# Will this change to a Trainium2 kernel pass its check?

The kernel runs 3 model parts in a row (electra, cnx2, lstm) on the 8 cores of one Trainium2 chip. It is written with Tile and Bass and kept as a source tree under src/, which a build step joins into one file. The check builds it, runs it in the instruction-level simulator with the race detector on, and compares the outputs with a reference. The source before the change passes.

## The change

~~~diff
--- a/src/common/stream.py
+++ b/src/common/stream.py
@@ -1,10 +1,9 @@
-from src.common.order import follow
 RING = 24
 class Stream:
     def __init__(self, kit):
         self.kit, self.turn = kit, 0
         self.ring = [kit.tc.alloc_semaphore(f"stream{i}") for i in range(RING)]
-    def load(self, queue, tile, parts, after=None):
+    def load(self, queue, tile, parts):
         if queue == "pool":
             for dst, src in parts:
                 self.kit.nc.gpsimd.dma_start(out=dst, in_=src)
@@ -12,14 +11,12 @@
         tc, engine = self.kit.tc, {"sp": self.kit.nc.sync, "act": self.kit.nc.scalar}[queue]
         sem = self.ring[self.turn % RING]
         self.turn += 1
-        with tc.tile_critical(name=f"load{self.turn}", done={(sem, 16 * len(parts)): [tile]}) as section:
+        with tc.tile_critical(name=f"load{self.turn}", done={(sem, 16 * len(parts)): [tile]}):
             for dst, src in parts:
                 engine.dma_start(out=dst, in_=src).then_inc(sem, 16)
-        if after is not None:
-            follow(self.kit, section, after.ins, "a load that should not run beside an exchange")
     def hold(self, sign):
         self.kit.nc.sync.dma_start(out=self.kit.held[:], in_=sign)
-    def run(self, loads, after=None):
+    def run(self, loads):
         for queue, tile, parts in loads:
-            self.load(queue, tile, parts, after)
+            self.load(queue, tile, parts)
 
--- a/src/electra/out.py
+++ b/src/electra/out.py
@@ -2,4 +2,6 @@
 def send(kit, ex):
     y0 = kit.y0
     ex.gather((kit.y0_d[FIRST:, :], y0[HALO : HALO + MAIN, :], "R p d -> S (R p) d"), (kit.y0_d[0:FIRST, :], y0[WINDOW:OWN, :], "R p d -> S (R p) d"))
+def store(kit):
+    kit.store(kit.outs[0], kit.y0_d)
 
--- a/src/lstm/load.py
+++ b/src/lstm/load.py
@@ -30,11 +30,8 @@
 def feed_forward(kit):
     one = kit.ins["lstm_w_mup"].rearrange("(r c) n -> c r n", c=CELLS)
     two = one[P:CELLS, :, :].rearrange("p (j h) n -> h p j n", h=2)
-    up = [(kit.w_mup[:, 2 * i : 2 * i + 2, :], one[0:P, 2 * i : 2 * i + 2, :]) for i in range(4)]
-    up += [(kit.w_mup[i * GROUP : (i + 1) * GROUP, 8:K, :], two[i]) for i in range(2)]
-    src = kit.ins["lstm_w_mdown"].rearrange("(k p) n -> p k n", p=P)
-    down = [(kit.w_mdown[:, :, i * 384 : (i + 1) * 384], src[:, :, i * 384 : (i + 1) * 384]) for i in range(4)]
-    return [("sp", kit.w_mup, [part]) for part in up] + [("sp", kit.w_mdown, [part]) for part in down]
+    up = [(kit.w_mup[:, 0:8, :], one[0:P])] + [(kit.w_mup[i * GROUP : (i + 1) * GROUP, 8:K, :], two[i]) for i in range(2)]
+    return [("sp", kit.w_mup, up), ("sp", kit.w_mdown, [(kit.w_mdown[:], kit.ins["lstm_w_mdown"].rearrange("(k p) n -> p k n", p=P))])]
 def residual(kit, c):
     src, dst = kit.y1_d[c.start : c.start + c.rows, :].rearrange("p (r c) -> p r c", c=CELLS)[:, rows(kit.pid % 4, 1), :], c.tile(kit, "x_cols")
     if not c.narrow:
--- a/src/lstm/pipeline.py
+++ b/src/lstm/pipeline.py
@@ -1,34 +1,32 @@
 from src.common import warm
 from src.common.order import follow
-from src.lstm import gates, leave, load, mlp, norm, project, step
+from src.lstm import gates, leave, mlp, norm, project, step
 from src.lstm.chunks import CHUNKS
 from src.lstm.config import FILL, STEPS
 GAPS = {
-    0: [("fill", 1, 0), ("load", 0), ("load", 1)], 1: [("fill", 1, 1), ("load", 2), ("load", 3)], 2: [("fill", 2, 0), ("prepare", 0), ("load", 4), ("load", 5)],
-    3: [("fill", 2, 1), ("prepare", 1), ("load", 6), ("old", 0, 0)], 4: [("project", 0), ("load", 7), ("old", 0, 1)],
-    5: [("fill", 3, 0), ("norm", 0), ("load", 8), ("old", 0, 2)], 6: [("turn", 0), ("fill", 3, 1), ("load", 9), ("old", 0, 3)],
-    7: [("up", 0), ("old", 1, 0)], 8: [("project", 1), ("down", 0, 0), ("old", 1, 1)], 9: [("down", 0, 1), ("down", 0, 2), ("norm", 1), ("old", 1, 2)],
-    10: [("turn", 1), ("total", 0), ("prepare", 2), ("prepare", 3), ("old", 1, 3)], 11: [("project", 2)],
+    0: [("fill", 1, 0)], 1: [("fill", 1, 1)], 2: [("fill", 2, 0), ("prepare", 0), ("old", 0)], 3: [("fill", 2, 1), ("prepare", 1), ("old", 1)],
+    4: [("project", 0), ("old", 2)], 5: [("fill", 3, 0), ("norm", 0), ("old", 3)], 6: [("turn", 0), ("fill", 3, 1)], 7: [("up", 0)],
+    8: [("project", 1), ("down", 0, 0)], 9: [("down", 0, 1), ("down", 0, 2), ("norm", 1)], 10: [("turn", 1), ("prepare", 2), ("prepare", 3)],
+    11: [("project", 2), ("up", 1)],
 }
 TAIL = [
-    ("project", 3), ("up", 1), ("store", 0), ("norm", 2), ("down", 1, 0), ("turn", 2), ("norm", 3), ("down", 1, 1), ("down", 1, 2), ("turn", 3), ("up", 2),
-    ("total", 1), ("down", 2, 0), ("down", 2, 1), ("down", 2, 2), ("up", 3), ("down", 3), ("store", 1), ("total", 2), ("total", 3), ("store", 2), ("store", 3),
+    ("project", 3), ("norm", 2), ("down", 1, 0), ("turn", 2), ("norm", 3), ("down", 1, 1), ("down", 1, 2), ("total", 0), ("turn", 3), ("up", 2),
+    ("down", 2, 0), ("down", 2, 1), ("down", 2, 2), ("up", 3), ("down", 3), ("total", 1), ("store", 0), ("total", 2), ("total", 3),
+    ("store", 1), ("store", 2), ("store", 3),
 ]
 class Pipeline:
-    def __init__(self, kit, work, psum, ex, stream):
-        self.kit, self.work, self.psum, self.ex, self.stream = kit, work, psum, ex, stream
+    def __init__(self, kit, work, psum, ex):
+        self.kit, self.work, self.psum, self.ex = kit, work, psum, ex
         self.gates, self.began = {}, None
     def fill(self, q, g):
         if q not in self.gates:
             self.gates[q] = gates.open_fill(self.psum)
         gates.fill(self.kit, self.gates[q], q, g)
-    def old(self, i, quarter):
-        out, src = self.kit.outs[i], (self.kit.y0_d, self.kit.y1_d)[i]
+    def old(self, quarter):
+        out, src = self.kit.outs[1], self.kit.y1_d
         rows = out.shape[0] // 4
         part = slice(quarter * rows, (quarter + 1) * rows)
         follow(self.kit, self.kit.store(out[part, :], src[part, :]).ins, self.began.ins, "no state is on its way")
-    def load(self, i):
-        self.stream.run([load.feed_forward(self.kit)[i]], after=self.began)
     def prepare(self, q):
         project.prepare(self.kit, self.psum, CHUNKS[q])
     def project(self, q):
--- a/src/schedule.py
+++ b/src/schedule.py
@@ -49,8 +49,8 @@
     attention.run(kit, work, psum)
     psum.use(one=[0, 1, 2, 3, 4, 5, 6])
     mix.send(kit, ex)
-    stream.hold(kit.mix_in[0:1, 0, 0:16])
-    stream.run(electra_load.last(kit) + cnx2_load.first(kit) + own)
+    stream.hold(kit.mix_out[0:1, 0, 0:16])
+    stream.run(electra_load.last(kit) + cnx2_load.first(kit) + own + lstm_load.back(kit, 2, 3))
     for c in columns[1:]:
         c.turn(psum)
     taps.build(kit, 0, range(3))
@@ -59,7 +59,7 @@
     ffn.up(kit, psum)
     taps.build(kit, 0, range(3, 6))
     ffn.down(kit, work, psum)
-    stream.run(cnx2_load.rest(kit))
+    stream.run(cnx2_load.rest(kit) + lstm_load.drive(kit, 0))
 def second_layer(kit, ex, work, psum, stream):
     nc = kit.nc
     psum.use(one=[0, 1, 2], sum=[3, 6], two=[4], small=[6])
@@ -69,6 +69,11 @@
         conv.run(half)
     for b in range(BLOCKS):
         send(kit, work, psum, ex, b, conv)
+        stream.hold(kit.tile(f"h_out{b}")[0:1, 5, 0:16])
+        if b == 0:
+            stream.run(lstm_load.drive(kit, 1, 2, 3) + lstm_load.projection(kit))
+        else:
+            electra_out.store(kit)
         if b == 0:
             enter.residual(kit, 0, kit.taken0, 0, WINDOW, masked=True)
             taps.build(kit, 1, range(2))
@@ -81,9 +86,10 @@
                 tables.vectors(kit, psum, n)
         warm.spin(kit, psum, 6)
         up.run(kit, work, psum, b)
-        stream.hold(kit.tile(f"hid{b}")[0:1, 0, 0:16])
-        stream.run(lstm_load.drive(kit, 2, 3) + lstm_load.projection(kit) if b else lstm_load.back(kit, 2, 3))
         down.partial(kit, work, psum, ex, b, None if b else lambda: electra_out.send(kit, ex))
+        if b == 0:
+            stream.hold(kit.y_out0[0:1, 0, 5, HALO : HALO + 16])
+            stream.run(lstm_load.feed_forward(kit))
         if b == 0:
             taps.build(kit, 1, range(3, 5))
             taps.build(kit, 1, range(5, 6), nc.scalar)
@@ -98,13 +104,10 @@
                 conv.run(half)
             else:
                 cnx2_out.turned(kit, ex, half)
-        if b == 0:
-            stream.hold(kit.u1[0:1, 5, 0:16])
-            stream.run(lstm_load.drive(kit, 0, 1))
     cnx2_out.rows(kit, psum, ex)
 def third_layer(kit, ex, work, psum, stream):
     psum.use(gates_a=[0, 1], gates_b=[2, 3], one=[4, 5, 6])
     for c in CHUNKS:
         stream.run(lstm_load.residual(kit, c))
-    Pipeline(kit, work, psum, ex, stream).run()
+    Pipeline(kit, work, psum, ex).run()
 
~~~

## Review

The diff moves loads, holds and stores inside src/schedule.py, drops the "after" order from Stream.load and moves the store of output 0 to electra_out.store. This read opens the hunks of src/schedule.py. Question: in what order do the holds, the loads and the compute stages stand there, and where are the pools and landings?

~~~text
$ cat -n src/schedule.py | sed -n '1,80p'
1	from concourse import bass, mybir
2	from src.common import consts, warm, zone
3	from src.common.arena import Arena
4	from src.common.exchange import Exchange
5	from src.common.kit import BF, Kit
6	from src.common.psum import Banks
7	from src.common.stream import Stream
8	from src.electra import attention, ffn, load as electra_load, mix, out as electra_out, plan as electra_plan, qkv
9	from src.cnx2 import down, enter, load as cnx2_load, out as cnx2_out, plan as cnx2_plan, taps, up
10	from src.cnx2.config import BLOCKS, HALO, HALVES, KD, MAIN, WINDOW
11	from src.cnx2.conv import Conv, send
12	from src.lstm import load as lstm_load, plan as lstm_plan, start, tables
13	from src.electra.config import HEAD, OWN
14	from src.lstm import gates
15	from src.lstm.chunks import CHUNKS, LANDING, PIECES
16	from src.lstm.config import DIM, KIN, TRAIL
17	from src.lstm.pipeline import Pipeline
18	ENGINES = {getattr(mybir.EngineType, x) for x in ("PE", "Activation", "DVE", "Pool", "SP")}
19	def run(tc, ins, outs):
20	    kit = Kit(tc, ins, outs)
21	    ex = Exchange(kit, 48)
22	    with tc.tile_pool(name="arena", bufs=1) as pool, tc.tile_pool(name="work", bufs=2) as work, tc.tile_pool(name="banks", bufs=1, space=bass.MemoryType.PSUM) as banks:
23	        kit.sb = Arena(pool, consts.buffers() + electra_plan.buffers() + cnx2_plan.buffers() + lstm_plan.buffers())
24	        psum = Banks(banks)
25	        zone.lay_out(kit, heads=HEAD, own=OWN, blocks=KD * MAIN, width=KD * WINDOW, trail=TRAIL)
26	        ex.landing("zone", "size_in0", "size_in1", "y1T_in")
27	        ex.landing(*[f"part_in{i}" for i in set(LANDING)], *[f"{name}{c.q}" for c in CHUNKS for name in ("o_in", "hT_in")])
28	        ex.landing_in_dram("y0_d", [640, 512], BF)
29	        ex.landing_in_dram("y1_d", [384, 768], BF)
30	        for c in CHUNKS[:-2]:
31	            ex.landing_in_dram(f"y2_d{c.q}", [c.rows, DIM], BF)
32	        with ex.open(), tc.manual_schedule(engines=ENGINES):
33	            stream = Stream(kit)
34	            first_layer(kit, ex, work, psum, stream)
35	            second_layer(kit, ex, work, psum, stream)
36	            third_layer(kit, ex, work, psum, stream)
37	def first_layer(kit, ex, work, psum, stream):
38	    stream.run(electra_load.first(kit))
39	    consts.build(kit)
40	    psum.use(one=[0, 1, 2, 3, 4, 5, 6])
41	    warm.spin(kit, psum, 8)
42	    columns = [electra_load.vectors(kit), cnx2_load.vectors(kit), lstm_load.vectors(kit)]
43	    stream.run(columns[0].loads("act"))
44	    everyones, own = lstm_load.small(kit)
45	    stream.run(columns[1].loads("pool") + columns[2].loads("pool"))
46	    stream.run(electra_load.own_rows(kit) + electra_load.rest(kit) + cnx2_load.gains(kit) + everyones + lstm_load.back(kit, 0, 1))
47	    qkv.run(kit, psum)
48	    psum.use(two=[0, 2], mix=[4], low=[6], high=[7])
49	    attention.run(kit, work, psum)
50	    psum.use(one=[0, 1, 2, 3, 4, 5, 6])
51	    mix.send(kit, ex)
52	    stream.hold(kit.mix_in[0:1, 0, 0:16])
53	    stream.run(electra_load.last(kit) + cnx2_load.first(kit) + own)
54	    for c in columns[1:]:
55	        c.turn(psum)
56	    taps.build(kit, 0, range(3))
57	    warm.spin(kit, psum, 6)
58	    mix.run(kit, work, psum)
59	    ffn.up(kit, psum)
60	    taps.build(kit, 0, range(3, 6))
61	    ffn.down(kit, work, psum)
62	    stream.run(cnx2_load.rest(kit))
63	def second_layer(kit, ex, work, psum, stream):
64	    nc = kit.nc
65	    psum.use(one=[0, 1, 2], sum=[3, 6], two=[4], small=[6])
66	    enter.run(kit, psum)
67	    conv = Conv(kit, psum, 0)
68	    for half in HALVES:
69	        conv.run(half)
70	    for b in range(BLOCKS):
71	        send(kit, work, psum, ex, b, conv)
72	        if b == 0:
73	            enter.residual(kit, 0, kit.taken0, 0, WINDOW, masked=True)
74	            taps.build(kit, 1, range(2))
75	            taps.build(kit, 1, range(2, 3), nc.scalar)
76	        else:
77	            down.keep_full(kit, 0, totals)
78	            enter.residual(kit, 1, [kit.x1_full[:, a, :] for a in range(KD)], HALO, MAIN)
79	            for n in PIECES:
80	                tables.build(kit, work, psum, n)
~~~

The read showed schedule.py up to line 80, with pools, Arena and landings at lines 22 to 31; it showed nothing on tile addresses. This read takes the rest of src/schedule.py. Question: what runs between the holds of hid and u1 and the third layer, and where does the pipeline begin?

~~~text
$ cat -n src/schedule.py | sed -n '80,140p'
80	                tables.build(kit, work, psum, n)
81	                tables.vectors(kit, psum, n)
82	        warm.spin(kit, psum, 6)
83	        up.run(kit, work, psum, b)
84	        stream.hold(kit.tile(f"hid{b}")[0:1, 0, 0:16])
85	        stream.run(lstm_load.drive(kit, 2, 3) + lstm_load.projection(kit) if b else lstm_load.back(kit, 2, 3))
86	        down.partial(kit, work, psum, ex, b, None if b else lambda: electra_out.send(kit, ex))
87	        if b == 0:
88	            taps.build(kit, 1, range(3, 5))
89	            taps.build(kit, 1, range(5, 6), nc.scalar)
90	            conv = Conv(kit, psum, 1)
91	        else:
92	            start.run(kit, psum)
93	            for k in range(KIN):
94	                gates.add_up(kit, k)
95	        warm.spin(kit, psum, 7)
96	        for half, totals in down.reduce(kit, psum, b):
97	            if b == 0:
98	                conv.run(half)
99	            else:
100	                cnx2_out.turned(kit, ex, half)
101	        if b == 0:
102	            stream.hold(kit.u1[0:1, 5, 0:16])
103	            stream.run(lstm_load.drive(kit, 0, 1))
104	    cnx2_out.rows(kit, psum, ex)
105	def third_layer(kit, ex, work, psum, stream):
106	    psum.use(gates_a=[0, 1], gates_b=[2, 3], one=[4, 5, 6])
107	    for c in CHUNKS:
108	        stream.run(lstm_load.residual(kit, c))
109	    Pipeline(kit, work, psum, ex, stream).run()
~~~

The second part of src/schedule.py named lstm_load.drive, back, projection and the diff feed_forward, but neither showed all their tiles. This read opens src/lstm/load.py, which the diff changes. Question: which tiles do these loads write, from which queues, and is src/lstm/load.py's feed_forward a list of nine or more entries indexed by ("load", i)?

~~~text
$ cat -n src/lstm/load.py | sed -n '1,60p'
1	from src.common.columns import Columns
2	from src.common.kit import P, rows
3	from src.lstm.config import CELLS, DIM, GROUP, GROUPS, K, THIRDS
4	def vectors(kit):
5	    cols = Columns(kit, "l")
6	    cols.add("b_mup", kit.ins["lstm_b_mup"])
7	    return cols
8	def mine(kit, gate):
9	    return rows(kit.pid * CELLS + gate * DIM, CELLS)
10	def small(kit):
11	    ins = kit.ins
12	    b_in = [(kit.b_in[:, g * CELLS : (g + 1) * CELLS], ins["lstm_b_in"][mine(kit, g)].unsqueeze(0)) for g in range(4)]
13	    norm = [(kit.norm8[:, i, :], ins[f"lstm_{name}"].rearrange("(r c) -> r c", r=8)) for i, name in enumerate(("g_m", "b_m", "b_mdown"))]
14	    whole = [(kit.h0, ins["lstm_h0"]), (kit.c0, ins["lstm_c0"]), (kit.l_b_o, ins["lstm_b_o"].unsqueeze(0))]
15	    return [("sp", tile, [(tile[:], src)]) for tile, src in whole] + [("sp", kit.norm8, norm)], [("sp", kit.b_in, b_in)]
16	def by_state(dst, w):
17	    low, high = slice(0, GROUP), slice(GROUP, P)
18	    one = w.rearrange("(r p t) n -> t p r n", r=8, t=GROUPS)
19	    two = w.rearrange("(j h p t) n -> h t p j n", j=4, h=2, t=GROUPS)
20	    return [(dst[low, 0:8, :], one[0]), (dst[high, 0:8, :], one[1]), (dst[low, 8:K, :], two[0, 2]), (dst[high, 8:K, :], two[1, 2])]
21	def gate_matrix(kit, name, gates, arrange):
22	    w, dst = kit.ins[f"lstm_{name}"], kit.tile(name)
23	    return [("sp", dst, arrange(dst[:, :, g * CELLS : (g + 1) * CELLS], w[:, mine(kit, g)])) for g in gates]
24	def drive(kit, *gates):
25	    return gate_matrix(kit, "w_in", gates, lambda dst, w: [(dst, w.rearrange("(k p) n -> p k n", p=P))])
26	def back(kit, *gates):
27	    return gate_matrix(kit, "w_back", gates, by_state)
28	def projection(kit):
29	    return [("sp", kit.l_w_o, by_state(kit.l_w_o[:], kit.ins["lstm_w_o"]))]
30	def feed_forward(kit):
31	    one = kit.ins["lstm_w_mup"].rearrange("(r c) n -> c r n", c=CELLS)
32	    two = one[P:CELLS, :, :].rearrange("p (j h) n -> h p j n", h=2)
33	    up = [(kit.w_mup[:, 2 * i : 2 * i + 2, :], one[0:P, 2 * i : 2 * i + 2, :]) for i in range(4)]
34	    up += [(kit.w_mup[i * GROUP : (i + 1) * GROUP, 8:K, :], two[i]) for i in range(2)]
35	    src = kit.ins["lstm_w_mdown"].rearrange("(k p) n -> p k n", p=P)
36	    down = [(kit.w_mdown[:, :, i * 384 : (i + 1) * 384], src[:, :, i * 384 : (i + 1) * 384]) for i in range(4)]
37	    return [("sp", kit.w_mup, [part]) for part in up] + [("sp", kit.w_mdown, [part]) for part in down]
38	def residual(kit, c):
39	    src, dst = kit.y1_d[c.start : c.start + c.rows, :].rearrange("p (r c) -> p r c", c=CELLS)[:, rows(kit.pid % 4, 1), :], c.tile(kit, "x_cols")
40	    if not c.narrow:
41	        return [("sp", dst, [(dst[0 : c.rows, :], src)])]
42	    n = CELLS // THIRDS
43	    return [("sp", dst, [(dst[j * c.rows : (j + 1) * c.rows, 0:n], src[:, :, j * n : (j + 1) * n]) for j in range(THIRDS)])]
~~~

The two reads showed ten single-part feed_forward entries, all on queue "sp" for w_mup and w_mdown, matching ("load", 0) to ("load", 9); drive writes w_in, back w_back, projection l_w_o. The diff loads them earlier. Hazards: shared bytes, a lost order against exchanges, ring semaphores. This grep follows the tile names. Question: where are they placed?

~~~text
$ grep -rnE 'w_mup|w_mdown|w_in\b|w_back|l_w_o|mix_out|h_out|y_out0|"hid|u1\b' src
src/electra/mix.py:5:    ex.scatter((kit.mix_in[:], kit.mix_out[:], "R e S t -> S e R t"))
src/electra/plan.py:27:        Buffer("mix_out", [HEAD, 8, OWN], BF, "attend", "mix"),
src/electra/attention.py:52:    nc, out = kit.nc, kit.mix_out
src/cnx2/down.py:22:        nc.scalar.copy(plain[:, a, :], product(kit, psum, b, kit.tile(f"hid{b}"), a, "one"))
src/cnx2/grn.py:4:    nc, hid, scaled = kit.nc, kit.tile(f"hid{b}"), kit.tile(f"scaled{b}")
src/cnx2/plan.py:26:            Buffer(f"h_out{b}", [P, KD, MAIN], BF, f"conv{b}", f"up{b}"),
src/cnx2/plan.py:27:            Buffer(f"hid{b}", [P, KH, ROWS], BF, f"up{b}", f"down{b}"),
src/cnx2/conv.py:16:    nc, out = kit.nc, kit.tile(f"h_out{b}")
src/cnx2/up.py:4:    nc, w, hid, squares = kit.nc, kit.tile(f"c_w_up{b}"), kit.tile(f"hid{b}"), kit.tile(f"squares{b}")
src/schedule.py:84:        stream.hold(kit.tile(f"hid{b}")[0:1, 0, 0:16])
src/schedule.py:102:            stream.hold(kit.u1[0:1, 5, 0:16])
src/common/shards.py:15:    out["lstm_w_mup"] = (None, CORES)
src/common/shards.py:17:    out["lstm_w_mdown"] = (CORES, None)
src/lstm/gates.py:5:    kit.nc.vector.tensor_tensor(kit.w_in[:, k, :], kit.w_in[:, k, :], kit.w_in[:, KIN + k, :], ALU.add)
src/lstm/gates.py:14:                out.rearrange("p (r w) -> p r w", r=2), lhsT=gate_columns(kit.w_in[:, k, :], g, t), rhs=x[:, 2 * q : 2 * q + 2, k, :],
src/lstm/gates.py:26:                tiles[g][:, lo : lo + BATCH], lhsT=gate_columns(kit.w_back[:, k, :], g, t), rhs=state, start=False, stop=k == K - 1, skip_group_check=True
src/lstm/mlp.py:10:            nc.tensor.matmul(out, lhsT=kit.w_mup[:, k, m * P : (m + 1) * P], rhs=h[:, :, k, :], start=k == 0, stop=k == K - 1)
src/lstm/mlp.py:16:        nc.tensor.matmul(ps[0 : c.rows, :], lhsT=hid[:, k, :], rhs=kit.w_mdown[:, k, n * WIDTH : (n + 1) * WIDTH], start=k == 0, stop=k == KH - 1)
src/lstm/mlp.py:29:                nc.tensor.matmul(ps[n * BATCH : (n + 1) * BATCH, 0:half], lhsT=hid[:, k, :], rhs=kit.w_mdown[:, k, lo : lo + half], start=k == 0, stop=k == KH - 1)
src/lstm/project.py:25:            nc.tensor.matmul(ps[band(i), width], lhsT=kit.trail[:, step, at : at + BATCH], rhs=kit.l_w_o[:, k, cols], start=k == 0, stop=k == K - 1)
src/lstm/plan.py:9:        Buffer("w_back", [P, K, GATES], BF, "start", "steps"),
src/lstm/plan.py:10:        Buffer("w_in", [P, K, GATES], BF, "start", "steps"),
src/lstm/plan.py:17:        Buffer("l_w_o", [P, K, CELLS], BF, "enter", "tail"),
src/lstm/plan.py:19:        Buffer("w_mup", [P, K, HID], BF, "enter", "tail"),
src/lstm/plan.py:20:        Buffer("w_mdown", [P, KH, DIM], BF, "enter", "tail"),
src/lstm/load.py:25:    return gate_matrix(kit, "w_in", gates, lambda dst, w: [(dst, w.rearrange("(k p) n -> p k n", p=P))])
src/lstm/load.py:27:    return gate_matrix(kit, "w_back", gates, by_state)
src/lstm/load.py:29:    return [("sp", kit.l_w_o, by_state(kit.l_w_o[:], kit.ins["lstm_w_o"]))]
src/lstm/load.py:31:    one = kit.ins["lstm_w_mup"].rearrange("(r c) n -> c r n", c=CELLS)
src/lstm/load.py:33:    up = [(kit.w_mup[:, 2 * i : 2 * i + 2, :], one[0:P, 2 * i : 2 * i + 2, :]) for i in range(4)]
src/lstm/load.py:34:    up += [(kit.w_mup[i * GROUP : (i + 1) * GROUP, 8:K, :], two[i]) for i in range(2)]
src/lstm/load.py:35:    src = kit.ins["lstm_w_mdown"].rearrange("(k p) n -> p k n", p=P)
src/lstm/load.py:36:    down = [(kit.w_mdown[:, :, i * 384 : (i + 1) * 384], src[:, :, i * 384 : (i + 1) * 384]) for i in range(4)]
src/lstm/load.py:37:    return [("sp", kit.w_mup, [part]) for part in up] + [("sp", kit.w_mdown, [part]) for part in down]
~~~

The grep placed w_in and w_back (src/lstm/plan.py lines 9, 10) from "start" and l_w_o, w_mup, w_mdown from "enter" to "tail". It did not show sharers. Hazards: bytes, ring counts, y1_d stores beside exchanges, and part_in, since the diff moves ("total", 0) after down 1 and ("total", 1) after down 2 and 3. This read follows LANDING from schedule.py lines 15 and 27. Question: which chunks share a part_in?

~~~text
$ cat -n src/lstm/chunks.py | sed -n '1,40p'
1	from src.lstm.config import BATCH
2	class Chunk:
3	    def __init__(self, q, first, steps):
4	        self.q, self.first, self.steps = q, first, steps
5	        self.rows = steps * BATCH
6	        self.piece = self.rows // 8
7	        self.start = first * BATCH
8	    def parts(self, kit):
9	        return kit.tile(f"part_in{LANDING[self.q]}")[0 : self.rows, :]
10	    @property
11	    def narrow(self):
12	        return self.rows == BATCH
13	    def tile(self, kit, name):
14	        return kit.tile(f"{name}{self.q}")
15	CHUNKS = [Chunk(q, first, steps) for q, (first, steps) in enumerate(((0, 4), (4, 4), (8, 3), (11, 1)))]
16	LANDING = (0, 1, 2, 0)
17	PIECES = sorted({c.piece for c in CHUNKS})
~~~

The landing of part_in comes from src/schedule.py line 27; which chunks share one is answered by src/lstm/chunks.py. The diff's src/lstm/pipeline.py imports leave. Question: does leave in src/lstm/leave.py read the part_in landing in total, and where does its gather land?

~~~text
$ cat -n src/lstm/leave.py | sed -n '1,50p'
1	from src.common.kit import ALU, F32, P
2	from src.lstm import tables
3	from src.lstm.chunks import CHUNKS
4	from src.lstm.config import CELLS, DIM
5	def landing(kit, c):
6	    if c is CHUNKS[-1]:
7	        return kit.y1T_in[0 : c.rows].rearrange("p r a t -> p (r a t)")[:, 0:DIM]
8	    return kit.part_in1[0 : c.rows, :] if c is CHUNKS[-2] else c.tile(kit, "y2_d")
9	def total(kit, psum, ex, c):
10	    nc, parts, y2 = kit.nc, c.parts(kit), c.tile(kit, "y2_")
11	    ps = psum.tile([P, 512], F32, name="y2_ps", tag="one")
12	    out = ps[0 : c.rows, 0:CELLS]
13	    nc.tensor.matmul(out, lhsT=kit.tile(f"pick{c.piece}")[:], rhs=kit.norm8[:, 2, :], start=True, stop=False)
14	    for r in range(8):
15	        nc.tensor.matmul(out, lhsT=tables.columns_of(kit, c.piece, r), rhs=parts[:, r * CELLS : (r + 1) * CELLS], start=False, stop=r == 7)
16	    nc.vector.tensor_tensor(y2[:], out, c.tile(kit, "o_in")[:], ALU.add)
17	    ex.gather((landing(kit, c), y2[:], "R (g i) c -> S (R i) (g c)", dict(i=c.piece)))
18	def store(kit, c):
19	    kit.store(kit.outs[2][c.start : c.start + c.rows, :], landing(kit, c))
~~~

Both answers: LANDING is (0, 1, 2, 0), so chunks 0 and 3 share part_in0; and total reads parts, while the gather of chunk 2's total lands in part_in1, chunk 1's parts. Each core's read must precede other cores' writes. This follows ex.gather from src/lstm/leave.py line 17 to Exchange, imported at src/schedule.py line 4. Question: does a send wait for the receivers to have read?

~~~text
$ cat -n src/common/exchange.py | sed -n '1,80p'
1	from contextlib import contextmanager
2	from src.common.kit import CORES
3	GROUP = [list(range(CORES))]
4	class Exchange:
5	    def __init__(self, kit, sems):
6	        self.kit, self.count, self.landings, self.cc = kit, sems, [], None
7	    def landing(self, *names):
8	        self.landings += [self.kit.sb[name] for name in names]
9	    def landing_in_dram(self, name, shape, dtype):
10	        self.kit.t[name] = self.kit.nc.dram_tensor(name, shape, dtype, addr_space="Shared")[:, :]
11	        self.landings.append(self.kit.t[name])
12	    @contextmanager
13	    def open(self):
14	        with self.kit.tc.collective(replica_groups=GROUP, shared_outs=[x[:] for x in self.landings], sems=self.count) as cc:
15	            self.cc, self.free = cc, list(cc.sems)
16	            yield
17	    def _send(self, parts, form):
18	        sem, total = self.free.pop(0), 0
19	        for out, src, pattern, *sizes in parts:
20	            total += self.cc.remote_dma_broadcast_einops(out, src, remote_sem=sem, sizes=sizes[0] if sizes else None, **{form: pattern})
21	        self.cc.wait_inc(sem, total, acquire=[part[0] for part in parts])
22	    def gather(self, *parts):
23	        self._send(parts, "repeat")
24	    def scatter(self, *parts):
25	        self._send(parts, "rearrange")
~~~

Beside the exchange protocol stands the order of sends in the diff's GAPS and TAIL, run by src/lstm/pipeline.py. Question: in the present source, which stages of Pipeline call an exchange, and in what order does TAIL run total, down, turn and store?

~~~text
$ cat -n src/lstm/pipeline.py | sed -n '12,90p'
12	}
13	TAIL = [
14	    ("project", 3), ("up", 1), ("store", 0), ("norm", 2), ("down", 1, 0), ("turn", 2), ("norm", 3), ("down", 1, 1), ("down", 1, 2), ("turn", 3), ("up", 2),
15	    ("total", 1), ("down", 2, 0), ("down", 2, 1), ("down", 2, 2), ("up", 3), ("down", 3), ("store", 1), ("total", 2), ("total", 3), ("store", 2), ("store", 3),
16	]
17	class Pipeline:
18	    def __init__(self, kit, work, psum, ex, stream):
19	        self.kit, self.work, self.psum, self.ex, self.stream = kit, work, psum, ex, stream
20	        self.gates, self.began = {}, None
21	    def fill(self, q, g):
22	        if q not in self.gates:
23	            self.gates[q] = gates.open_fill(self.psum)
24	        gates.fill(self.kit, self.gates[q], q, g)
25	    def old(self, i, quarter):
26	        out, src = self.kit.outs[i], (self.kit.y0_d, self.kit.y1_d)[i]
27	        rows = out.shape[0] // 4
28	        part = slice(quarter * rows, (quarter + 1) * rows)
29	        follow(self.kit, self.kit.store(out[part, :], src[part, :]).ins, self.began.ins, "no state is on its way")
30	    def load(self, i):
31	        self.stream.run([load.feed_forward(self.kit)[i]], after=self.began)
32	    def prepare(self, q):
33	        project.prepare(self.kit, self.psum, CHUNKS[q])
34	    def project(self, q):
35	        project.run(self.kit, self.psum, self.ex, CHUNKS[q])
36	    def norm(self, q):
37	        norm.run(self.kit, self.work, self.psum, CHUNKS[q])
38	    def turn(self, q):
39	        norm.turned(self.kit, self.psum, self.ex, CHUNKS[q])
40	    def up(self, q):
41	        mlp.up(self.kit, self.psum, CHUNKS[q])
42	    def down(self, q, *third):
43	        (mlp.down if third else mlp.down_at_once)(self.kit, self.psum, self.ex, CHUNKS[q], *third)
44	    def total(self, q):
45	        leave.total(self.kit, self.psum, self.ex, CHUNKS[q])
46	    def store(self, q):
47	        leave.store(self.kit, CHUNKS[q])
48	    def run(self):
49	        warm.spin(self.kit, self.psum, 10)
50	        for g in range(2):
51	            self.fill(0, g)
52	        for i in range(STEPS):
53	            self.began = step.run(self.kit, self.work, self.ex, self.gates[i // FILL], i)
54	            self.emit(GAPS[i])
55	        self.emit(TAIL)
56	    def emit(self, items):
57	        for name, *args in items:
58	            getattr(self, name)(*args)
~~~

Answer: _send in src/common/exchange.py lines 17 to 21 issues the broadcast, then wait_inc on its own semaphore; nothing there waits for a receiver's read. In the new tail, total 2 can follow a peer's down 2, which now precedes that peer's total 1. Following cc.wait_inc from line 21: where in lib/concourse do wait_inc and the send stand?

~~~text
$ grep -rnE 'def (wait_inc|remote_dma_broadcast_einops|remote_dma_broadcast|collective)|acquire\b.*(list|=)|class .*Collective' lib/concourse
(library or docs, not printed)
~~~

The grep hit users of wait_inc in lib/concourse/kernels/custom_comms and one stream subclass of TileCollectiveContext at quad_alltoall.py line 736; it did not show the engine or whether the wait blocks. The docs may state it for the same call in src/common/exchange.py line 21. Question: does wait_inc hold its engine?

~~~text
$ grep -rnE 'wait_inc|TileCollectiveContext|remote_dma_broadcast_einops' docs
(library or docs, not printed)
~~~

The docs pointed to 02-tile.md lines 120, 319, 328 and 329 and to gpsimd sends. They did not show whether wait_inc holds its engine. Following TileCollectiveContext from line 319, this grep seeks its definition. Question: where is wait_inc defined?

~~~text
$ grep -rnE 'def wait_inc|class TileCollectiveContext|wait_inc.{0,60}(engine|Pool|gpsimd|GpSimd|block|later|reader|consumer)' lib/concourse
(library or docs, not printed)
~~~

The grep pointed to lib/concourse/tile.py line 603 for the class and line 727 for wait_inc, and to a block_collective option at open_sends.py line 656, so a default wait likely does not hold the send engine. This read opens the definition that src/common/exchange.py line 21 calls without that option. Question: which engines wait by default, and does a later send wait?

~~~text
$ cat -n lib/concourse/tile.py | sed -n '724,803p'
(library or docs, not printed)
~~~

Answer: by its docstring in tile.py, a wait_inc on one of the block's own semaphores and without block_collective, as in src/common/exchange.py line 21, executes nothing itself; the core's later reads and writes of the acquired buffers are held until the arrivals are in, as are some other instructions that the docstring lists. Nothing read makes total 2's gather wait for a peer's total 1. Still open: ring reuse, Arena addresses, the y_out0 hold and kit.store. Question: does the detector report part_in1?

## Verdict

1. The change moves weight loads and the stores of outputs 0 and 1 earlier and alters TAIL: total 1 moves from before down 2 to after down 3, directly ahead of store 0 and total 2.
2. Chunk 1's parts are part_in1 (chunks.py 9, 16); total 1 reads them in matmuls (leave.py 15). The gather of total 2 lands in part_in1 on every core (leave.py 8, 17).
3. Before: a core issued total 1, then down 2. A peer's total 2 reads part_in2, filled by down 2, so that arrival likely implied that the core's earlier reads of part_in1 were over.
4. Now: down 2 and down 3 both precede total 1. A fast core has all of part_in2 while a slow peer has not read part_in1. The slow peer's total 1 gather goes to y2_d1, read by store 1, which follows total 2; store 0 needs only total 0.
5. Exchange._send has no receiver handshake (exchange.py 17-21), and its wait_inc, on one of the block's own semaphores and without block_collective, executes nothing itself (tile.py 745-754). Nothing read orders the remote write after the peer's read: this likely fires.
6. part_in0, shared by chunks 0 and 3: total 0 still precedes turn 3, up 3 and down 3, so likely ordered; norm.turned was not read.
7. w_in, w_back, l_w_o, w_mup and w_mdown: plan.py 9-20 starts them at "start" or "enter"; addresses unread, so open. Ring reuse, the y_out0 hold and the queue of electra_out.store are open, weighed lower.

Forecast: data race.

## The check

~~~text
tile_stack_electra_cnx2_lstm.py: 46 modules, 1228 lines
E   concourse.bass_interp.WorkerRaceCondition: Worker process crashed during simulation: 2 (exit code 1), 3 (exit code 1), 4 (exit code 1), 5 (exit code 1), 6 (exit code 1), 7 (exit code 1), 8 (exit code 1)
E   Worker 2 raised bass_rust.RaceCondition: Multi-core race on part_in1_108: prior op issued by core 1, current op issued by core 5 (detected on core 1)
E   WRITE(part_in1_108) without proper synchronization with prior op READ(part_in1_108) which is core 1 PE instruction #3938, but this WRITE is only synchronized with core 1 PE instructions through #3826.
E   Prior Instruction I-3356 :  PE Matmult wait:S[DMAHOSTGEN1_88]>=208 out=[dt.float32@y2_ps_3354_set:[[512, 128], [1, 192]]] in=[dt.bfloat16@part_in1_108_set:[[1536, 128], [1, 192]], dt.bfloat16@spread16_1270_set+112:[[240, 128], [1, 128]]] start_tensor_calc=False stop_tensor_calc=False tile_size=(128, 128) tile_position=(0, 0) ldweights=False  layer=timed_kernel
E   Current Instruction I-3380 :  PL RemoteDMABroadcastHostgenTriggerAnt wait:S[DVE_88]>=335 out=[dt.bfloat16@part_in1_108_set:[[1536, 96], [1, 1536]]] in=[dt.bfloat16@y2_2_3368_set:[[192, 96], [1, 192]]] contiguous_bytes=384 remote_sem=142 remote_sem_name=collective_41_88 local_sem_update=SyncUpdate(sync_type='semaphore', id=191, ant_name='DMAHOSTGEN3_88', update_mode='sem-add-imm', update_value=16, update_reg=None) src_stride_d=0 src_stride_i=3145728 src_stride_j=262144 dst_stride_s=3145728 dst_stride_i=384 dst_stride_j=262144 dim_i=8 dim_j=12 dst_shared=False cce=0 cce_dtype=0 replica_group_size=8 port_peer_only=False  layer=timed_kernel
E   Prior READ AP: PhysicalAccessPattern(ap=[[1536, 128], [1, 192]], offset=0, dtype=dt.bfloat16, dynamic_ap_info=None, memref='part_in1_108', memsetref='part_in1_108_set', shape_register=None, bass_ap=None)
E   Current WRITE AP: PhysicalAccessPattern(ap=[[1536, 12], [192, 8], [1, 192]], offset=92160, dtype=dt.bfloat16, dynamic_ap_info=None, memref='part_in1_108', memsetref='part_in1_108_set', shape_register=None, bass_ap=None)
E   Shadow view of prior READ:2303
E   Shadow view of current WRITE:2363
E   Prior Instruction Traceback:
E     File "test_sim_stack_electra_cnx2_lstm.py", line 1161, in test_tile_stack_electra_cnx2_lstm
E       _rtest()
E     File "test_sim_stack_electra_cnx2_lstm.py", line 867, in test_tile_stack_electra_cnx2_lstm
E       _ret = tile_stack_electra_cnx2_lstm_kernel(tc, ins, outs)
E     File "src/main.py:6, in tile_stack_electra_cnx2_lstm_kernel
E       schedule__run(tc, ins, outs)
E     File "src/schedule.py:36, in schedule__run
E       schedule__third_layer(kit, ex, work, psum, stream)
E     File "src/schedule.py:112, in schedule__third_layer
E       lstm_pipeline__Pipeline(kit, work, psum, ex).run()
E     File "src/lstm/pipeline.py:53, in run
E       self.emit(lstm_pipeline__TAIL)
E     File "src/lstm/pipeline.py:56, in emit
E       getattr(self, name)(*args)
E     File "src/lstm/pipeline.py:43, in total
E       lstm_leave__total(self.kit, self.psum, self.ex, lstm_chunks__CHUNKS[q])
E     File "src/lstm/leave.py:15, in lstm_leave__total
E       nc.tensor.matmul(out, lhsT=lstm_tables__columns_of(kit, c.piece, r), rhs=parts[:, r * lstm_config__CELLS : (r + 1) * lstm_config__CELLS], start=False, stop=r == 7)
E   Current Instruction Traceback:
E     File "test_sim_stack_electra_cnx2_lstm.py", line 1161, in test_tile_stack_electra_cnx2_lstm
E       _rtest()
E     File "test_sim_stack_electra_cnx2_lstm.py", line 867, in test_tile_stack_electra_cnx2_lstm
E       _ret = tile_stack_electra_cnx2_lstm_kernel(tc, ins, outs)
E     File "src/main.py:6, in tile_stack_electra_cnx2_lstm_kernel
E       schedule__run(tc, ins, outs)
E     File "src/schedule.py:36, in schedule__run
E       schedule__third_layer(kit, ex, work, psum, stream)
E     File "src/schedule.py:112, in schedule__third_layer
E       lstm_pipeline__Pipeline(kit, work, psum, ex).run()
E     File "src/lstm/pipeline.py:53, in run
...
E       trigger = self.tc.nc.gpsimd.remote_dma_broadcast_einops(
E     File "concourse/bass.py", line 830, in remote_dma_broadcast_einops
E   (The other workers' errors are in this exception's `raised`, and on stderr.)
1 failed
~~~

## Finding the cause

Answer: the detector names part_in1, with total 1's matmul on core 1 as the prior read and total 2's broadcast from core 5 as the write. Still open was part_in0: total 0's reads of it should be over on every core before down 3's scatter lands there. Following turn, which src/lstm/pipeline.py line 39 sends to norm.turned. Question: does turned use the PE before its exchange, after total 0's matmuls?

~~~text
$ cat -n src/lstm/norm.py | sed -n '1,60p'
1	from src.common.kit import ALU, BF, F32, P
2	from src.lstm.config import CELLS, EPS, GROUP
3	def run(kit, work, psum, c):
4	    nc, v, vectors, n = kit.nc, c.tile(kit, "o_in"), kit.tile(f"vectors{c.piece}"), c.rows
5	    tile = lambda name, m: work.tile([P, m], F32, name=name)[0:n, :]
6	    six, mv, both, var = tile("n_stats", 6), tile("n_mv", 2), tile("n_both", 2), tile("n_var", 1)
7	    nc.vector.bn_stats(six, v[:])
8	    nc.vector.bn_aggr(mv, six)
9	    nc.vector.scalar_tensor_tensor(mv[:, 1:2], mv[:, 0:1], mv[:, 0:1], mv[:, 1:2], ALU.mult, ALU.add)
10	    ps = psum.tile([P, 512], F32, name="n_ps", tag="one")
11	    nc.tensor.matmul(ps[0:n, 0:2], lhsT=kit.tile(f"mean{c.piece}")[:], rhs=mv, start=True, stop=True)
12	    nc.vector.tensor_copy(both, ps[0:n, 0:2])
13	    nc.vector.scalar_tensor_tensor(var, both[:, 0:1], both[:, 0:1], both[:, 1:2], ALU.mult, ALU.subtract)
14	    nc.vector.tensor_scalar(var, var, -1.0, EPS, ALU.mult, ALU.add)
15	    nc.gpsimd.tensor_tensor(var, var, kit.minus_half[0:n, :], ALU.pow)
16	    mid, h = tile("n_mid", CELLS), c.tile(kit, "normed")[:]
17	    nc.vector.scalar_tensor_tensor(mid, v[:], both[:, 0:1], vectors[:, 0, :], ALU.subtract, ALU.mult)
18	    nc.vector.scalar_tensor_tensor(h, mid, var, vectors[:, 1, :], ALU.mult, ALU.add)
19	def turned(kit, psum, ex, c):
20	    nc, n, h, out = kit.nc, c.rows, c.tile(kit, "normed"), c.tile(kit, "hT_out")
21	    ident = kit.ident[0:n, 0:n]
22	    ps = psum.tile([P, 1024], BF, name="turn_ps", tag="one")
23	    nc.tensor.transpose(ps[:, 0:n], h[:, 0:P], ident)
24	    for half in range(2):
25	        nc.tensor.transpose(ps[half * GROUP : (half + 1) * GROUP, P : P + n], h[:, P:CELLS], ident)
26	    nc.vector.tensor_copy(out[:, 0:8, :].rearrange("p r i -> p (r i)"), ps[:, 0:n])
27	    for half in range(2):
28	        part = slice(half * GROUP, (half + 1) * GROUP)
29	        nc.vector.tensor_copy(out[part, 8:12, :], ps[part, P : P + n].rearrange("p (j h i) -> p j h i", h=2, i=c.piece)[:, :, half, :])
30	    ex.gather((c.tile(kit, "hT_in")[:], out[:], "R p k i -> S p R k i"))
~~~

Whether norm.turned uses the PE is answered by src/lstm/norm.py. The same point bears on the cure for part_in1, where down 2 stood after total 1 before the change. Following Pipeline.down at src/lstm/pipeline.py lines 42 and 43 to mlp. Question: which matmuls and which exchange form the down stages of chunks 2 and 3, and where do they land?

~~~text
$ cat -n src/lstm/mlp.py | sed -n '1,45p'
1	from src.common.kit import ACT, F32, P
2	from src.lstm.config import BATCH, DIM, K, KH, THIRDS
3	WIDTH = 512
4	def up(kit, psum, c):
5	    nc, h, hid = kit.nc, c.tile(kit, "hT_in"), c.tile(kit, "m_hid")
6	    for m in range(KH):
7	        ps = psum.tile([P, 512], F32, name="mup_ps", tag="one")
8	        out = ps[:, 0 : c.rows].rearrange("p (s i) -> p s i", i=c.piece)
9	        for k in range(K):
10	            nc.tensor.matmul(out, lhsT=kit.w_mup[:, k, m * P : (m + 1) * P], rhs=h[:, :, k, :], start=k == 0, stop=k == K - 1)
11	        nc.scalar.activation(hid[:, m, :], ps[:, 0 : c.rows], ACT.Relu, bias=kit.l_col("b_mup", m), scale=1.0)
12	def down(kit, psum, ex, c, n):
13	    nc, hid, part = kit.nc, c.tile(kit, "m_hid"), c.tile(kit, "part_out")
14	    ps = psum.tile([P, 512], F32, name="mdown_ps", tag="one")
15	    for k in range(KH):
16	        nc.tensor.matmul(ps[0 : c.rows, :], lhsT=hid[:, k, :], rhs=kit.w_mdown[:, k, n * WIDTH : (n + 1) * WIDTH], start=k == 0, stop=k == KH - 1)
17	    copy = nc.vector.tensor_copy if n % 2 else nc.scalar.copy
18	    copy(part[0 : c.rows, n * WIDTH : (n + 1) * WIDTH], ps[0 : c.rows, :])
19	    if n == THIRDS - 1:
20	        ex.scatter((c.parts(kit), part[0 : c.rows, :], "R (S i) c -> S (R i) c", dict(i=c.piece)))
21	def down_at_once(kit, psum, ex, c):
22	    nc, hid, part = kit.nc, c.tile(kit, "m_hid"), c.tile(kit, "part_out")
23	    rows, half = slice(0, THIRDS * BATCH), WIDTH // 2
24	    for i in range(2):
25	        ps = psum.tile([P, 512], F32, name="mdown_ps", tag="one")
26	        for k in range(KH):
27	            for n in range(THIRDS):
28	                lo = n * WIDTH + i * half
29	                nc.tensor.matmul(ps[n * BATCH : (n + 1) * BATCH, 0:half], lhsT=hid[:, k, :], rhs=kit.w_mdown[:, k, lo : lo + half], start=k == 0, stop=k == KH - 1)
30	        copy = nc.scalar.copy if i else nc.vector.tensor_copy
31	        copy(part[rows, i * half : (i + 1) * half], ps[rows, 0:half])
32	    ex.scatter((c.parts(kit), part[rows, 0:WIDTH], "R (n S i) c -> S (R i) (n c)", dict(n=THIRDS, i=c.piece)))
~~~

Answer: norm.turned does PE transposes (norm.py lines 23 to 25) before its gather, so total 0's reads precede turn 3, a peer's up 3 and its down 3. Both down forms use PE matmuls before scattering to the parts of their chunk (mlp.py lines 16 and 20, 29 and 32). Question: is part_in1 free of races once total 1's matmuls again precede down 2's?

The detector names part_in1: a broadcast from core 5 (instruction I-3380, source y2_2) writes it on core 1 while core 1's PE matmul I-3356 (src/lstm/leave.py line 15, in total 1) is unordered with it; the write is ordered only with PE instructions through #3826, the read is #3938. leave.py line 8 lands chunk 2's gather in part_in1, which LANDING gives to chunk 1's parts. Core 5 needs core 1's down 2 scatter for its total 2, so that scatter orders what core 1's PE did before it. The change moved ("total", 1) in TAIL from before down 2 to after down 3, so core 1's read fell behind the scatter that vouched for it. The wait_inc in src/common/exchange.py line 21, on one of the block's own semaphores and without block_collective, executes nothing itself.

~~~diff
--- a/src/lstm/pipeline.py
+++ b/src/lstm/pipeline.py
@@ -11,7 +11,7 @@
 }
 TAIL = [
     ("project", 3), ("norm", 2), ("down", 1, 0), ("turn", 2), ("norm", 3), ("down", 1, 1), ("down", 1, 2), ("total", 0), ("turn", 3), ("up", 2),
-    ("down", 2, 0), ("down", 2, 1), ("down", 2, 2), ("up", 3), ("down", 3), ("total", 1), ("store", 0), ("total", 2), ("total", 3),
+    ("total", 1), ("down", 2, 0), ("down", 2, 1), ("down", 2, 2), ("up", 3), ("down", 3), ("store", 0), ("total", 2), ("total", 3),
     ("store", 1), ("store", 2), ("store", 3),
 ]
 class Pipeline:
~~~

The part_in1 race should be gone, because down 2's matmuls again follow total 1's on the PE and its scatter must arrive before a peer's total 2. The check likely passes; a second fault hidden behind the first, in the earlier weight loads or the ring of semaphores, is possible since their addresses and counts were not read.

~~~text
tile_stack_electra_cnx2_lstm.py: 46 modules, 1228 lines
Relative error of output 0 in the simulator: 3.222e-03
Relative error of output 1 in the simulator: 4.461e-03
Relative error of output 2 in the simulator: 5.401e-03
1 passed
~~~

## Why

In src/lstm/leave.py, total reads its chunk's parts in PE matmuls, and chunk 2's gather lands in part_in1, which LANDING in src/lstm/chunks.py gives to chunk 1's parts. The change moved ("total", 1) in TAIL from before down 2 to after down 3. A core's down 2 scatter, whose arrival in part_in2 a peer's total 2 reads, then no longer followed that core's total 1 matmuls, so it did not order them before the peer's gather. The race detector reported core 5's write of part_in1 as unordered with core 1's read. With ("total", 1) alone moved back before down 2, the check passed.

In these runs, part_in1's reuse held with total 1 ahead of the down 2 whose arrivals total 2 reads, and raced with total 1 behind down 3.

Read before the verdict: src/schedule.py:1-80, src/schedule.py:80-140, src/lstm/load.py:1-60, src/lstm/chunks.py:1-40, src/lstm/leave.py:1-50, src/common/exchange.py:1-80, src/lstm/pipeline.py:12-90, lib/concourse/tile.py:724-803.
